# Will this change to a Trainium2 kernel pass its check?

The kernel runs 3 model parts in a row (electra, cnx2, lstm) on the 8 cores of one Trainium2 chip. It is written with Tile and Bass and kept as a source tree under src/, which a build step joins into one file. The check builds it, runs it in the instruction-level simulator with the race detector on, and compares the outputs with a reference. The source before the change passes.

## The change

~~~diff
--- a/src/cnx2/load.py
+++ b/src/cnx2/load.py
@@ -17,7 +17,7 @@
     edge = np.ones((8, WINDOW), np.float32)
     edge[0, :HALO] = 0.0
     edge[7, WINDOW - HALO :] = 0.0
-    out = [whole(kit, "edge", kit.nc.inline_tensor(edge, name="edge_table")[rows(kit.pid, 1), :].to_broadcast([P, WINDOW])), weight(kit, "w_up", 0), weight(kit, "w_down", 0)]
+    out = [whole(kit, "edge", kit.nc.inline_tensor(edge, name="edge_table")[rows(kit.pid(), 1), :].to_broadcast([P, WINDOW])), weight(kit, "w_up", 0), weight(kit, "w_down", 0)]
     return out
 def gains(kit):
     return [whole(kit, f"c_{name}{b}", kit.ins[f"cnx2_{name}{b}"].partition_broadcast(MAIN)) for b in range(BLOCKS) for name in ("g_a", "b_a")]
--- a/src/common/kit.py
+++ b/src/common/kit.py
@@ -12,16 +12,15 @@
         self.tc, self.nc = tc, tc.nc
         self.ins, self.outs = {k: whole(v) for k, v in ins.items()}, [whole(x) for x in outs]
         self.t, self.sb = {}, None
-        self._pid = None
+        self._pid = {}
     def __getattr__(self, name):
         if name.startswith("__"):
             raise AttributeError(name)
         return self.t[name] if name in self.t else self.sb[name]
-    @property
-    def pid(self):
-        if self._pid is None:
-            self._pid = self.nc.sync.partition_id()
-        return self._pid
+    def pid(self, queue="sp"):
+        if queue not in self._pid:
+            self._pid[queue] = {"sp": self.nc.sync, "act": self.nc.scalar}[queue].partition_id()
+        return self._pid[queue]
     def store(self, out, src, engine=None):
         return (engine or self.nc.sync).dma_start(out=out, in_=src, max_dma_last_dim=STORE)
     def tile(self, name):
--- a/src/electra/load.py
+++ b/src/electra/load.py
@@ -12,7 +12,7 @@
     cols.add("b_up", kit.ins["electra_b_up"])
     return cols
 def own_rows(kit):
-    x, dst, pid = kit.ins["electra_x"], kit.x_own, kit.pid
+    x, dst, pid = kit.ins["electra_x"], kit.x_own, kit.pid()
     edge = WINDOW - HALO
     right = (pid * (MAIN // 16) + (FIRST + MAIN) // 16) % (ROWS // 16)
     parts = [
--- a/src/lstm/load.py
+++ b/src/lstm/load.py
@@ -5,8 +5,8 @@
     cols = Columns(kit, "l")
     cols.add("b_mup", kit.ins["lstm_b_mup"])
     return cols
-def mine(kit, gate):
-    return rows(kit.pid * CELLS + gate * DIM, CELLS)
+def mine(kit, gate, queue="sp"):
+    return rows(kit.pid(queue) * CELLS + gate * DIM, CELLS)
 def small(kit):
     ins = kit.ins
     b_in = [(kit.b_in[:, g * CELLS : (g + 1) * CELLS], ins["lstm_b_in"][mine(kit, g)].unsqueeze(0)) for g in range(4)]
@@ -18,11 +18,11 @@
     one = w.rearrange("(r p t) n -> t p r n", r=8, t=GROUPS)
     two = w.rearrange("(j h p t) n -> h t p j n", j=4, h=2, t=GROUPS)
     return [(dst[low, 0:8, :], one[0]), (dst[high, 0:8, :], one[1]), (dst[low, 8:K, :], two[0, 2]), (dst[high, 8:K, :], two[1, 2])]
-def gate_matrix(kit, name, gates, arrange):
+def gate_matrix(kit, name, gates, arrange, queue="sp"):
     w, dst = kit.ins[f"lstm_{name}"], kit.tile(name)
-    return [("sp", dst, arrange(dst[:, :, g * CELLS : (g + 1) * CELLS], w[:, mine(kit, g)])) for g in gates]
-def drive(kit, *gates):
-    return gate_matrix(kit, "w_in", gates, lambda dst, w: [(dst, w.rearrange("(k p) n -> p k n", p=P))])
+    return [(queue, dst, arrange(dst[:, :, g * CELLS : (g + 1) * CELLS], w[:, mine(kit, g, queue)])) for g in gates]
+def drive(kit, *gates, queue="sp"):
+    return gate_matrix(kit, "w_in", gates, lambda dst, w: [(dst, w.rearrange("(k p) n -> p k n", p=P))], queue)
 def back(kit, *gates):
     return gate_matrix(kit, "w_back", gates, by_state)
 def projection(kit):
@@ -35,7 +35,7 @@
 def down(kit):
     return [("sp", kit.w_mdown, [(kit.w_mdown[:], kit.ins["lstm_w_mdown"].rearrange("(k p) n -> p k n", p=P))])]
 def residual(kit, c):
-    src, dst = kit.y1_d[c.start : c.start + c.rows, :].rearrange("p (r c) -> p r c", c=CELLS)[:, rows(kit.pid % 4, 1), :], c.tile(kit, "x_cols")
+    src, dst = kit.y1_d[c.start : c.start + c.rows, :].rearrange("p (r c) -> p r c", c=CELLS)[:, rows(kit.pid() % 4, 1), :], c.tile(kit, "x_cols")
     if not c.narrow:
         return [("sp", dst, [(dst[0 : c.rows, :], src)], [kit.y1_d])]
     n = CELLS // THIRDS
--- a/src/lstm/pipeline.py
+++ b/src/lstm/pipeline.py
@@ -1,4 +1,3 @@
-from src.common import warm
 from src.common.order import follow
 from src.lstm import gates, leave, mlp, norm, project, step
 from src.lstm.chunks import CHUNKS
@@ -7,11 +6,11 @@
     0: [("fill", 1, 0)], 1: [("fill", 1, 1), ("old", 0, 0)], 2: [("fill", 2, 0), ("prepare", 0), ("old", 0, 1)], 3: [("fill", 2, 1), ("prepare", 1), ("old", 0, 2)],
     4: [("project", 0), ("old", 0, 3)], 5: [("fill", 3, 0), ("norm", 0), ("old", 1, 0)], 6: [("turn", 0), ("fill", 3, 1), ("old", 1, 1)], 7: [("up", 0), ("old", 1, 2)],
     8: [("project", 1), ("down", 0, 0), ("old", 1, 3)], 9: [("down", 0, 1), ("down", 0, 2), ("norm", 1)], 10: [("turn", 1), ("prepare", 2), ("prepare", 3), ("total", 0)],
-    11: [("project", 2), ("up", 1), ("spin", 4)],
+    11: [("project", 2), ("up", 1)],
 }
 TAIL = [
-    ("project", 3), ("spin", 3), ("norm", 2), ("down", 1, 0), ("turn", 2), ("store", 0), ("spin", 3), ("norm", 3), ("down", 1, 1), ("down", 1, 2), ("turn", 3), ("up", 2),
-    ("down", 2, 0), ("total", 1), ("down", 2, 1), ("down", 2, 2), ("up", 3), ("down", 3), ("store", 1), ("total", 2), ("total", 3), ("store", 2), ("store", 3),
+    ("project", 3), ("norm", 2), ("down", 1, 0), ("turn", 2), ("store", 0), ("norm", 3), ("down", 1, 1), ("down", 1, 2), ("turn", 3), ("up", 2),
+    ("down", 2, 0), ("down", 2, 1), ("down", 2, 2), ("up", 3), ("down", 3), ("total", 1), ("store", 1), ("total", 2), ("total", 3), ("store", 2), ("store", 3),
 ]
 class Pipeline:
     def __init__(self, kit, work, psum, ex):
@@ -26,8 +25,6 @@
         rows = out.shape[0] // 4
         part = slice(quarter * rows, (quarter + 1) * rows)
         follow(self.kit, self.kit.store(out[part, :], src[part, :]).ins, self.began.ins, "no state is on its way")
-    def spin(self, count):
-        warm.spin(self.kit, self.psum, count)
     def prepare(self, q):
         project.prepare(self.kit, self.psum, CHUNKS[q])
     def project(self, q):
--- a/src/schedule.py
+++ b/src/schedule.py
@@ -39,6 +39,7 @@
 def first_layer(kit, ex, work, psum, stream):
     stream.run(electra_load.first(kit))
     consts.build(kit)
+    kit.pid("act")
     psum.use(one=[0, 1, 2, 3, 4, 5, 6])
     warm.spin(kit, psum, 8)
     columns = [electra_load.vectors(kit), cnx2_load.vectors(kit), lstm_load.vectors(kit)]
@@ -73,7 +74,7 @@
         send(kit, work, psum, ex, b, conv)
         stream.hold(kit.tile(f"h_out{b}")[0:1, 5, 0:16])
         if b == 0:
-            stream.run(lstm_load.drive(kit, 0, 1, 2, 3))
+            stream.run(lstm_load.drive(kit, 0, 1) + lstm_load.drive(kit, 2, 3, queue="act"))
         else:
             stream.run(lstm_load.projection(kit) + lstm_load.down(kit))
         if b == 0:
~~~

## Review

The diff moves the loads of gates 2 and 3 of w_in to a queue named act in src/schedule.py, adds kit.pid("act") to first_layer, and removes the spins from src/lstm/pipeline.py. This read of src/schedule.py asks where first_layer, the stream and the PSUM banks are set, and what surrounds the moved drive loads.

~~~text
$ cat -n src/schedule.py | sed -n '30,108p'
30	        ex.landing_in_dram("y1_d", [384, 768], BF)
31	        for c in CHUNKS[:-2]:
32	            ex.landing_in_dram(f"y2_d{c.q}", [c.rows, DIM], BF)
33	        with ex.open(), tc.manual_schedule(engines=ENGINES):
34	            stream = Stream(kit)
35	            kit.t["pipeline"] = MatmulPipeline(kit, "pipeline")
36	            first_layer(kit, ex, work, psum, stream)
37	            second_layer(kit, ex, work, psum, stream)
38	            third_layer(kit, ex, work, psum, stream)
39	def first_layer(kit, ex, work, psum, stream):
40	    stream.run(electra_load.first(kit))
41	    consts.build(kit)
42	    psum.use(one=[0, 1, 2, 3, 4, 5, 6])
43	    warm.spin(kit, psum, 8)
44	    columns = [electra_load.vectors(kit), cnx2_load.vectors(kit), lstm_load.vectors(kit)]
45	    everyones, own = lstm_load.small(kit)
46	    for c in columns:
47	        stream.run(c.loads("pool"))
48	    stream.run(electra_load.own_rows(kit) + electra_load.rest(kit) + cnx2_load.gains(kit) + everyones + lstm_load.back(kit, 0))
49	    qkv.run(kit, psum)
50	    psum.use(two=[0, 2], mix=[4], turn=[6, 7])
51	    attention.run(kit, work, psum)
52	    psum.use(one=[0, 1, 2, 3, 4, 5, 6])
53	    mix.send(kit, ex)
54	    stream.hold(kit.mix_out[0:1, 0, 0:16])
55	    stream.run(electra_load.last(kit) + cnx2_load.first(kit) + own + lstm_load.back(kit, 1, 2))
56	    for c in columns:
57	        c.turn(psum)
58	    taps.build(kit, 0, range(3))
59	    warm.spin(kit, psum, 6)
60	    mix.run(kit, work, psum)
61	    ffn.up(kit, psum)
62	    taps.build(kit, 0, range(3, 6))
63	    ffn.down(kit, work, psum)
64	    stream.run(cnx2_load.rest(kit))
65	def second_layer(kit, ex, work, psum, stream):
66	    nc = kit.nc
67	    psum.use(one=[0, 1, 2], sum=[3, 6], two=[4], small=[6])
68	    enter.run(kit, psum)
69	    conv = Conv(kit, psum, 0)
70	    for half in HALVES:
71	        conv.run(half)
72	    for b in range(BLOCKS):
73	        send(kit, work, psum, ex, b, conv)
74	        stream.hold(kit.tile(f"h_out{b}")[0:1, 5, 0:16])
75	        if b == 0:
76	            stream.run(lstm_load.drive(kit, 0, 1, 2, 3))
77	        else:
78	            stream.run(lstm_load.projection(kit) + lstm_load.down(kit))
79	        if b == 0:
80	            enter.residual(kit, 0, kit.taken0, 0, WINDOW, masked=True)
81	            taps.build(kit, 1, range(2))
82	            taps.build(kit, 1, range(2, 3), nc.scalar)
83	        else:
84	            down.keep_full(kit, 0, totals)
85	            enter.residual(kit, 1, [kit.x1_full[:, a, :] for a in range(KD)], HALO, MAIN)
86	            for n in PIECES:
87	                tables.build(kit, work, psum, n)
88	                tables.vectors(kit, psum, n)
89	        warm.spin(kit, psum, 6)
90	        up.run(kit, work, psum, b)
91	        down.partial(kit, work, psum, ex, b, None if b else lambda: electra_out.send(kit, ex))
92	        if b == 0:
93	            stream.hold(kit.y_out0[0:1, 0, 5, HALO : HALO + 16])
94	            stream.run(lstm_load.up(kit) + lstm_load.back(kit, 3))
95	        if b == 0:
96	            taps.build(kit, 1, range(3, 5))
97	            taps.build(kit, 1, range(5, 6), nc.scalar)
98	            conv = Conv(kit, psum, 1)
99	        else:
100	            start.run(kit, psum)
101	            for k in range(KIN):
102	                gates.add_up(kit, k)
103	        warm.spin(kit, psum, 7)
104	        for half, totals in down.reduce(kit, psum, b):
105	            if b == 0:
106	                conv.run(half)
107	            else:
108	                cnx2_out.turned(kit, ex, half)
~~~

Lines 74-76 of src/schedule.py show that stream.hold takes 16 elements of h_out0 and then the stream runs lstm_load.drive; within lines 30-108 the banks are set by psum.use at lines 42, 50, 52 and 67. Stream itself was not shown. As Stream(kit) at line 34 is a name from common code, this read asks of src/common/stream.py which queues hold guards and whether a load named act is ordered after it.

~~~text
$ cat -n src/common/stream.py | sed -n '1,60p'
1	RING = 24
2	class Stream:
3	    def __init__(self, kit):
4	        self.kit, self.turn = kit, 0
5	        self.ring = [kit.tc.alloc_semaphore(f"stream{i}") for i in range(RING)]
6	    def load(self, queue, tile, parts, reads=()):
7	        if queue == "pool":
8	            for dst, src in parts:
9	                self.kit.nc.gpsimd.dma_start(out=dst, in_=src)
10	            return
11	        tc, engine = self.kit.tc, {"sp": self.kit.nc.sync, "act": self.kit.nc.scalar}[queue]
12	        sem = self.ring[self.turn % RING]
13	        self.turn += 1
14	        with tc.tile_critical(name=f"load{self.turn}", done={(sem, 16 * len(parts)): [tile, *reads]}):
15	            for dst, src in parts:
16	                engine.dma_start(out=dst, in_=src).then_inc(sem, 16)
17	    def hold(self, sign):
18	        self.kit.nc.sync.dma_start(out=self.kit.held[:], in_=sign)
19	    def run(self, loads):
20	        for one in loads:
21	            self.load(*one)
~~~

Lines 1-18 of src/common/stream.py show that act goes to nc.scalar, that hold at line 18 issues on nc.sync, and that the sp and act loads share a ring of 24 semaphores. Hazards: a ring semaphore reached by sp and act increments at once; w_in memory overwritten under an older tenant; an act load blocking the scalar engine; a bad pid on act; lost waits after the removed spins. From the diff's drive, this read asks how many loads each function gives.

~~~text
$ cat -n src/lstm/load.py | sed -n '1,60p'
1	from src.common.columns import Columns
2	from src.common.kit import P, rows
3	from src.lstm.config import CELLS, DIM, GROUP, GROUPS, K, THIRDS
4	def vectors(kit):
5	    cols = Columns(kit, "l")
6	    cols.add("b_mup", kit.ins["lstm_b_mup"])
7	    return cols
8	def mine(kit, gate):
9	    return rows(kit.pid * CELLS + gate * DIM, CELLS)
10	def small(kit):
11	    ins = kit.ins
12	    b_in = [(kit.b_in[:, g * CELLS : (g + 1) * CELLS], ins["lstm_b_in"][mine(kit, g)].unsqueeze(0)) for g in range(4)]
13	    norm = [(kit.norm8[:, i, :], ins[f"lstm_{name}"].rearrange("(r c) -> r c", r=8)) for i, name in enumerate(("g_m", "b_m", "b_mdown"))]
14	    whole = [(kit.h0, ins["lstm_h0"]), (kit.c0, ins["lstm_c0"]), (kit.l_b_o, ins["lstm_b_o"].unsqueeze(0))]
15	    return [("sp", tile, [(tile[:], src)]) for tile, src in whole] + [("sp", kit.norm8, norm)], [("sp", kit.b_in, b_in)]
16	def by_state(dst, w):
17	    low, high = slice(0, GROUP), slice(GROUP, P)
18	    one = w.rearrange("(r p t) n -> t p r n", r=8, t=GROUPS)
19	    two = w.rearrange("(j h p t) n -> h t p j n", j=4, h=2, t=GROUPS)
20	    return [(dst[low, 0:8, :], one[0]), (dst[high, 0:8, :], one[1]), (dst[low, 8:K, :], two[0, 2]), (dst[high, 8:K, :], two[1, 2])]
21	def gate_matrix(kit, name, gates, arrange):
22	    w, dst = kit.ins[f"lstm_{name}"], kit.tile(name)
23	    return [("sp", dst, arrange(dst[:, :, g * CELLS : (g + 1) * CELLS], w[:, mine(kit, g)])) for g in gates]
24	def drive(kit, *gates):
25	    return gate_matrix(kit, "w_in", gates, lambda dst, w: [(dst, w.rearrange("(k p) n -> p k n", p=P))])
26	def back(kit, *gates):
27	    return gate_matrix(kit, "w_back", gates, by_state)
28	def projection(kit):
29	    return [("sp", kit.l_w_o, by_state(kit.l_w_o[:], kit.ins["lstm_w_o"]))]
30	def up(kit):
31	    one = kit.ins["lstm_w_mup"].rearrange("(r c) n -> c r n", c=CELLS)
32	    two = one[P:CELLS, :, :].rearrange("p (j h) n -> h p j n", h=2)
33	    up = [(kit.w_mup[:, 0:8, :], one[0:P])] + [(kit.w_mup[i * GROUP : (i + 1) * GROUP, 8:K, :], two[i]) for i in range(2)]
34	    return [("sp", kit.w_mup, up)]
35	def down(kit):
36	    return [("sp", kit.w_mdown, [(kit.w_mdown[:], kit.ins["lstm_w_mdown"].rearrange("(k p) n -> p k n", p=P))])]
37	def residual(kit, c):
38	    src, dst = kit.y1_d[c.start : c.start + c.rows, :].rearrange("p (r c) -> p r c", c=CELLS)[:, rows(kit.pid % 4, 1), :], c.tile(kit, "x_cols")
39	    if not c.narrow:
40	        return [("sp", dst, [(dst[0 : c.rows, :], src)], [kit.y1_d])]
41	    n = CELLS // THIRDS
42	    return [("sp", dst, [(dst[j * c.rows : (j + 1) * c.rows, 0:n], src[:, :, j * n : (j + 1) * n]) for j in range(THIRDS)], [kit.y1_d])]
~~~

From the diff's drive and kit.pid, this grep asks where w_in is placed in SBUF, who reads it, and whether any use of kit.pid as a property is left over after it becomes a method.

~~~text
$ grep -rnE 'w_in\b|w_back|\bpid\b|partition_id|\bheld\b|stream\.(run|hold)|\.ring\b' src
src/electra/load.py:15:    x, dst, pid = kit.ins["electra_x"], kit.x_own, kit.pid
src/electra/load.py:17:    right = (pid * (MAIN // 16) + (FIRST + MAIN) // 16) % (ROWS // 16)
src/electra/load.py:19:        (dst[HALO:edge, :], x[rows(pid * MAIN + FIRST, MAIN), :]),
src/electra/load.py:20:        (dst[0:HALO, :], x[rows(pid * MAIN + (FIRST - HALO), HALO), :]),
src/electra/load.py:22:        (dst[WINDOW:OWN, :], x[rows(pid * EXTRA, EXTRA), :]),
src/cnx2/load.py:20:    out = [whole(kit, "edge", kit.nc.inline_tensor(edge, name="edge_table")[rows(kit.pid, 1), :].to_broadcast([P, WINDOW])), weight(kit, "w_up", 0), weight(kit, "w_down", 0)]
src/schedule.py:40:    stream.run(electra_load.first(kit))
src/schedule.py:47:        stream.run(c.loads("pool"))
src/schedule.py:48:    stream.run(electra_load.own_rows(kit) + electra_load.rest(kit) + cnx2_load.gains(kit) + everyones + lstm_load.back(kit, 0))
src/schedule.py:54:    stream.hold(kit.mix_out[0:1, 0, 0:16])
src/schedule.py:55:    stream.run(electra_load.last(kit) + cnx2_load.first(kit) + own + lstm_load.back(kit, 1, 2))
src/schedule.py:64:    stream.run(cnx2_load.rest(kit))
src/schedule.py:74:        stream.hold(kit.tile(f"h_out{b}")[0:1, 5, 0:16])
src/schedule.py:76:            stream.run(lstm_load.drive(kit, 0, 1, 2, 3))
src/schedule.py:78:            stream.run(lstm_load.projection(kit) + lstm_load.down(kit))
src/schedule.py:93:            stream.hold(kit.y_out0[0:1, 0, 5, HALO : HALO + 16])
src/schedule.py:94:            stream.run(lstm_load.up(kit) + lstm_load.back(kit, 3))
src/schedule.py:113:        stream.run(lstm_load.residual(kit, c))
src/common/kit.py:21:    def pid(self):
src/common/kit.py:23:            self._pid = self.nc.sync.partition_id()
src/common/stream.py:5:        self.ring = [kit.tc.alloc_semaphore(f"stream{i}") for i in range(RING)]
src/common/stream.py:12:        sem = self.ring[self.turn % RING]
src/common/stream.py:18:        self.kit.nc.sync.dma_start(out=self.kit.held[:], in_=sign)
src/common/consts.py:12:        Buffer("held", [1, 16], BF, "start", "tail"),
src/lstm/gates.py:5:    kit.nc.vector.tensor_tensor(kit.w_in[:, k, :], kit.w_in[:, k, :], kit.w_in[:, KIN + k, :], ALU.add)
src/lstm/gates.py:14:                out.rearrange("p (r w) -> p r w", r=2), lhsT=gate_columns(kit.w_in[:, k, :], g, t), rhs=x[:, 2 * q : 2 * q + 2, k, :],
src/lstm/gates.py:26:                tiles[g][:, lo : lo + BATCH], lhsT=gate_columns(kit.w_back[:, k, :], g, t), rhs=state, start=i == 0 and t == 0 and k == 0, stop=k == K - 1, skip_group_check=True
src/lstm/plan.py:9:        Buffer("w_back", [P, K, GATES], BF, "start", "steps"),
src/lstm/plan.py:10:        Buffer("w_in", [P, K, GATES], BF, "start", "steps"),
src/lstm/load.py:9:    return rows(kit.pid * CELLS + gate * DIM, CELLS)
src/lstm/load.py:25:    return gate_matrix(kit, "w_in", gates, lambda dst, w: [(dst, w.rearrange("(k p) n -> p k n", p=P))])
src/lstm/load.py:27:    return gate_matrix(kit, "w_back", gates, by_state)
src/lstm/load.py:38:    src, dst = kit.y1_d[c.start : c.start + c.rows, :].rearrange("p (r c) -> p r c", c=CELLS)[:, rows(kit.pid % 4, 1), :], c.tile(kit, "x_cols")
~~~

The grep shows every kit.pid use converted by the diff, w_in placed from start to steps at src/lstm/plan.py:10, and its readers at src/lstm/gates.py lines 5 and 14. Lines 21-25 of src/lstm/load.py show four loads, one part each, on the same tile. This read asks of src/lstm/gates.py, and so of w_in's readers, which engines touch the tile and what orders them after the loads.

~~~text
$ cat -n src/lstm/gates.py | sed -n '1,45p'
1	from src.common.kit import ALU, F32, P
2	from src.lstm.config import BATCH, FILL, GROUPS, K, KIN, gate_columns, state_column
3	TAGS = ("gates_a", "gates_b")
4	def add_up(kit, k):
5	    kit.nc.vector.tensor_tensor(kit.w_in[:, k, :], kit.w_in[:, k, :], kit.w_in[:, KIN + k, :], ALU.add)
6	def open_fill(psum):
7	    return [psum.tile([P, 512], F32, name=tag, tag=tag) for tag in TAGS]
8	def fill(kit, tiles, q, g):
9	    nc, x = kit.nc, kit.y1T_in
10	    for t in range(GROUPS):
11	        out = tiles[g][:, t * FILL * BATCH : (t + 1) * FILL * BATCH]
12	        for k in range(KIN):
13	            nc.tensor.matmul(
14	                out.rearrange("p (r w) -> p r w", r=2), lhsT=gate_columns(kit.w_in[:, k, :], g, t), rhs=x[:, 2 * q : 2 * q + 2, k, :],
15	                start=q > 0 and t == 0 and k == 0, stop=False, skip_group_check=True,
16	            )
17	        nc.tensor.matmul(out, lhsT=gate_columns(kit.b_in[:], g, t), rhs=kit.ones_row[:, 0 : FILL * BATCH], start=False, stop=False, skip_group_check=True)
18	def recur(kit, tiles, i, g):
19	    first = None
20	    for t in range(GROUPS):
21	        lo = (t * FILL + i % FILL) * BATCH
22	        for k in range(K):
23	            col = state_column(k)
24	            state = kit.trail[:, i - 1, col : col + BATCH] if i else kit.h0T[:, k, :]
25	            one = kit.nc.tensor.matmul(
26	                tiles[g][:, lo : lo + BATCH], lhsT=gate_columns(kit.w_back[:, k, :], g, t), rhs=state, start=i == 0 and t == 0 and k == 0, stop=k == K - 1, skip_group_check=True
27	            )
28	            first = first or one
29	    return first
30	def of_step(tiles, i, g):
31	    return tiles[g][:, 0 : GROUPS * FILL * BATCH].rearrange("p (t s b) -> p t s b", t=GROUPS, s=FILL)[:, :, i % FILL, :]
~~~

Those lines show the vector add at line 5 and the tensor matmuls at line 14 reading w_in across the columns of the four gates; the ordering after the loads was not shown there and rests on tile_critical's done map at src/common/stream.py:14. This grep asks in lib where tile_critical is defined and how done, its semaphore counts and repeated use of one semaphore are handled.

~~~text
$ grep -rnE 'def tile_critical|done\b.*(sem|tile)|done: |class .*[Cc]ritical|critical.*(wait|sem)' lib/concourse
(library or docs, not printed)
~~~

The grep pointed to lib/concourse/tile_rust.pyi lines 849-854 for tile_critical and its done map, and to line 1127 for the boundary instructions. This read of lines 845-910 asks how done orders a second section on the same semaphore, whether the section waits on the tile's other accesses, and whether two queues may share a semaphore.

~~~text
$ cat -n lib/concourse/tile_rust.pyi | sed -n '845,910p'
(library or docs, not printed)
~~~

Of tile_critical, those lines show only the signature, so the ordering of a reused semaphore stays open. This grep in docs asks what the text says of the done argument of tile_critical, its counts, its semaphores and which waits the section takes on entry, since the diff puts two of the w_in loads on another queue.

~~~text
$ grep -rnE 'done=|`done`|tile_critical|then_inc' docs
(library or docs, not printed)
~~~

The docs grep pointed to docs/trainium-docs/programming-models/02-tile.md lines 118-160, where sections with done may share a semaphore and counts run from the section's entry. Whether two sections in flight on different engines may share one, and what an overlapping whole-tile load waits on, was not shown. This read of those lines asks both, for the act loads on the ring at src/common/stream.py:12-14.

~~~text
$ cat -n docs/trainium-docs/programming-models/02-tile.md | sed -n '118,176p'
(library or docs, not printed)
~~~

Lines 147-157 say of sections with done= that the listed values are counted from the entry, that an increment of a listed semaphore is held back until the section before it has made its count (line 174 excepts increments from other cores), and that later code which depends on what the body does with a listed tile waits for the tile's value; this closes the shared ring count and the w_in reads at src/lstm/gates.py:5 and 14. The reordered TAIL is left. pipeline.py imports leave before and after the change; this read of src/lstm/leave.py asks what total and store use, and with what tiles.

~~~text
$ cat -n src/lstm/leave.py | sed -n '1,60p'
1	from src.common.kit import ALU, F32, P
2	from src.lstm import tables
3	from src.lstm.chunks import CHUNKS
4	from src.lstm.config import CELLS, DIM
5	def landing(kit, c):
6	    if c is CHUNKS[-1]:
7	        return kit.y1T_in[0 : c.rows].rearrange("p r a t -> p (r a t)")[:, 0:DIM]
8	    if c is CHUNKS[-2]:
9	        return kit.hT_in0[0 : c.rows].rearrange("p r k i -> p (r k i)")[:, 0:DIM]
10	    return c.tile(kit, "y2_d")
11	def total(kit, psum, ex, c):
12	    nc, parts, y2 = kit.nc, c.parts(kit), c.tile(kit, "y2_")
13	    ps = psum.tile([P, 512], F32, name="y2_ps", tag="one")
14	    out = ps[0 : c.rows, 0:CELLS]
15	    nc.tensor.matmul(out, lhsT=kit.tile(f"pick{c.piece}")[:], rhs=kit.norm8[:, 2, :], start=True, stop=False)
16	    for r in range(8):
17	        nc.tensor.matmul(out, lhsT=tables.columns_of(kit, c.piece, r), rhs=parts[:, r * CELLS : (r + 1) * CELLS], start=False, stop=r == 7)
18	    nc.vector.tensor_tensor(y2[:], out, c.tile(kit, "o_in")[:], ALU.add)
19	    ex.gather((landing(kit, c), y2[:], "R (g i) c -> S (R i) (g c)", dict(i=c.piece)))
20	def store(kit, c):
21	    kit.store(kit.outs[2][c.start : c.start + c.rows, :], landing(kit, c), kit.nc.scalar if c is CHUNKS[-1] else None)
~~~

Lines 12-19 of src/lstm/leave.py show total reading c.parts, o_in and columns_of, writing y2 and gathering into landing, with PSUM tag one. The diff moves total of chunk 1 behind down of chunks 2 and 3. This grep asks, in src/lstm, where parts, o_in, y2_ and the landings hT_in0 lie, and whether chunks share them.

~~~text
$ grep -rnE 'parts\b|y_in|o_in|hT_in|"y2_|\bex\.|\.ex\b|follow\(|def (down|up|turn|norm|project|total|tile)\b|psum\.(use|tile)' src/lstm
src/lstm/gates.py:7:    return [psum.tile([P, 512], F32, name=tag, tag=tag) for tag in TAGS]
src/lstm/step.py:21:    ex.gather(
src/lstm/norm.py:4:    nc, v, vectors, n = kit.nc, c.tile(kit, "o_in"), kit.tile(f"vectors{c.piece}"), c.rows
src/lstm/norm.py:10:    ps = psum.tile([P, 512], F32, name="n_ps", tag="one")
src/lstm/norm.py:22:    ps = psum.tile([P, 1024], BF, name="turn_ps", tag="one")
src/lstm/norm.py:30:    ex.gather((c.tile(kit, "hT_in")[:], out[:], "R p k i -> S p R k i"))
src/lstm/start.py:7:    ps = psum.tile([P, 1024], BF, name="turn_ps", tag="one")
src/lstm/start.py:14:    ps = psum.tile([P, 1024], BF, name="turn_ps", tag="one")
src/lstm/tables.py:15:    ps = psum.tile([P, 1024], BF, name="turn_ps", tag="one")
src/lstm/tables.py:20:    ps = psum.tile([P, 512], F32, name="norm8_ps", tag="one")
src/lstm/mlp.py:4:def up(kit, psum, c):
src/lstm/mlp.py:5:    nc, w, h, hid = kit.nc, kit.w_mup, c.tile(kit, "hT_in"), c.tile(kit, "m_hid")
src/lstm/mlp.py:14:def down(kit, psum, ex, c, n):
src/lstm/mlp.py:16:    ps = psum.tile([P, 512], F32, name="mdown_ps", tag="one")
src/lstm/mlp.py:22:        ex.scatter((c.parts(kit), part[0 : c.rows, :], "R (S i) c -> S (R i) c", dict(i=c.piece)))
src/lstm/mlp.py:27:        ps = psum.tile([P, 512], F32, name="mdown_ps", tag="one")
src/lstm/mlp.py:34:    ex.scatter((c.parts(kit), part[rows, 0:WIDTH], "R (n S i) c -> S (R i) (n c)", dict(n=THIRDS, i=c.piece)))
src/lstm/project.py:13:    parts, width = extent(c)
src/lstm/project.py:14:    ps = psum.tile([P, 512], F32, name="proj_ps", tag="one")
src/lstm/project.py:17:    kit.nc.vector.tensor_tensor(c.tile(kit, "rest")[parts, width], ps[parts, width], c.tile(kit, "x_cols")[parts, width], ALU.add)
src/lstm/project.py:19:    nc, (parts, width) = kit.nc, extent(c)
src/lstm/project.py:20:    out = c.tile(kit, "o_out")[parts, width]
src/lstm/project.py:21:    ps = psum.tile([P, 512], F32, name="proj_ps", tag="one")
src/lstm/project.py:26:    nc.vector.tensor_tensor(out, ps[parts, width], c.tile(kit, "rest")[parts, width], ALU.add)
src/lstm/project.py:28:    ex.scatter((c.tile(kit, "o_in")[:], out, form, sizes))
src/lstm/plan.py:38:            Buffer(f"o_in{q}", [c.rows, CELLS], F32, "start", "tail"),
src/lstm/plan.py:39:            Buffer(f"y2_{q}", [c.rows, CELLS], BF, "steps", "tail"),
src/lstm/plan.py:41:            Buffer(f"hT_in{q}", [P, 8, K, c.piece], BF, "start", "tail"),
src/lstm/leave.py:9:        return kit.hT_in0[0 : c.rows].rearrange("p r k i -> p (r k i)")[:, 0:DIM]
src/lstm/leave.py:10:    return c.tile(kit, "y2_d")
src/lstm/leave.py:11:def total(kit, psum, ex, c):
src/lstm/leave.py:12:    nc, parts, y2 = kit.nc, c.parts(kit), c.tile(kit, "y2_")
src/lstm/leave.py:13:    ps = psum.tile([P, 512], F32, name="y2_ps", tag="one")
src/lstm/leave.py:17:        nc.tensor.matmul(out, lhsT=tables.columns_of(kit, c.piece, r), rhs=parts[:, r * CELLS : (r + 1) * CELLS], start=False, stop=r == 7)
src/lstm/leave.py:18:    nc.vector.tensor_tensor(y2[:], out, c.tile(kit, "o_in")[:], ALU.add)
src/lstm/leave.py:19:    ex.gather((landing(kit, c), y2[:], "R (g i) c -> S (R i) (g c)", dict(i=c.piece)))
src/lstm/chunks.py:8:    def parts(self, kit):
src/lstm/chunks.py:10:            return kit.hT_in1[0 : self.rows].rearrange("p r k i -> p (r k i)")[:, 0:DIM]
src/lstm/chunks.py:15:    def tile(self, kit, name):
src/lstm/load.py:30:def up(kit):
(54 lines in all)
~~~

The grep places o_in, y2_ and hT_in in buffers with a number per chunk at src/lstm/plan.py:38-41, and shows that src/lstm/chunks.py:10 lets one chunk's parts lie in hT_in1; where the other chunks' parts lie was not shown. This read of src/lstm/chunks.py asks which chunks share a parts tile that down of chunk 2 or 3 could overwrite before total of chunk 1 has read it.

~~~text
$ cat -n src/lstm/chunks.py | sed -n '1,40p'
1	from src.lstm.config import BATCH, DIM
2	class Chunk:
3	    def __init__(self, q, first, steps):
4	        self.q, self.first, self.steps = q, first, steps
5	        self.rows = steps * BATCH
6	        self.piece = self.rows // 8
7	        self.start = first * BATCH
8	    def parts(self, kit):
9	        if self is CHUNKS[-1]:
10	            return kit.hT_in1[0 : self.rows].rearrange("p r k i -> p (r k i)")[:, 0:DIM]
11	        return kit.tile(f"part_in{self.q}")[0 : self.rows, :]
12	    @property
13	    def narrow(self):
14	        return self.rows == BATCH
15	    def tile(self, kit, name):
16	        return kit.tile(f"{name}{self.q}")
17	CHUNKS = [Chunk(q, first, steps) for q, (first, steps) in enumerate(((0, 4), (4, 4), (8, 3), (11, 1)))]
18	PIECES = sorted({c.piece for c in CHUNKS})
~~~

Lines 8-11 of src/lstm/chunks.py answer that chunks 0 to 2 name their own part_in tiles and chunk 3 uses hT_in1, so no name is shared with chunk 1's parts. The ring count and the w_in reads are closed; whether an act load blocks the scalar engine stays open, and the bytes of part_in at its placement and the semaphores inside ex.scatter and ex.gather were not read and stay open. Does the changed kernel pass the check?

## Verdict

1. The change puts w_in loads for gates 2 and 3 on nc.scalar with an act partition id, removes the pipeline's spins and moves total 1 behind down 3.
2. Ring semaphore: src/common/stream.py:1-16 shares 24 semaphores. Before, sp issued all four w_in loads; now act issues those of gates 2 and 3. By the Tile page, lines 147, 157 and 174, the listed values of a section with done= are counted from its entry, and an increment of a listed semaphore, unless it comes from another core, is held back until the section before it has made its count. Closed.
3. w_in: src/lstm/plan.py:10 holds it from start to steps. Loads write separate gate columns (src/lstm/load.py:23); the readers at src/lstm/gates.py:5 and 14 wait on the listed tile. Closed. The hold at src/common/stream.py:18 is on nc.sync.
4. Partition id: the grep's old property uses are all converted in the diff. Closed.
5. Act blocking: the ring waits point to earlier sections, so a cycle is unlikely; the scalar queue was not listed, so this is weighed as open.
6. Total 1 after down 3 weighs most. Parts are part_in1 for chunk 1, part_in2 for chunk 2 and hT_in1 for chunk 3 (src/lstm/chunks.py:8-11); o_in and y2_ are numbered by chunk (src/lstm/plan.py:38-39). So down of chunks 2 and 3 lands in none of part_in1, o_in1 and y2_1. The bytes of part_in and the exchange's semaphores were not read: open, judged likely safe.

Forecast: passes.

## The check

~~~text
tile_stack_electra_cnx2_lstm.py: 47 modules, 1263 lines
Relative error of output 0 in the simulator: 3.222e-03
Relative error of output 1 in the simulator: 4.457e-03
Relative error of output 2 in the simulator: 5.399e-03
1 passed
~~~

## What the pass rests on

The check printed 1 passed with three relative errors below 6e-3, so the changed kernel passes. The grep before the verdict listed lines 38, 39 and 41 of src/lstm/plan.py, without part_in. This read of src/lstm/plan.py asks how part_in1 and hT_in1 are placed, since the moved total 1 rests on down 3 landing apart from the parts of chunk 1.

~~~text
$ cat -n src/lstm/plan.py | sed -n '1,60p'
1	from src.common.arena import Buffer
2	from src.common.kit import BF, F32, P
3	from src.lstm.chunks import CHUNKS, PIECES
4	from src.lstm.config import BATCH, CELLS, DIM, GATES, HID, K, KH, STEPS, TRAIL, WIDE
5	def buffers():
6	    out = [
7	        Buffer("l_rows", [P, P], BF, "start", "mix"),
8	        Buffer("l_cols", [P, P], F32, "start", "tail"),
9	        Buffer("w_back", [P, K, GATES], BF, "start", "steps"),
10	        Buffer("w_in", [P, K, GATES], BF, "start", "steps"),
11	        Buffer("b_in", [1, GATES], BF, "start", "steps"),
12	        Buffer("h0", [BATCH, DIM], BF, "start", "drive"),
13	        Buffer("c0", [BATCH, CELLS], BF, "start", "drive"),
14	        Buffer("h0T", [P, K, BATCH], BF, "start", "steps"),
15	        Buffer("cell", [P, WIDE], F32, "start", "steps"),
16	        Buffer("zone", [P, STEPS * TRAIL], BF, "start", "tail"),
17	        Buffer("l_w_o", [P, K, CELLS], BF, "enter", "tail"),
18	        Buffer("l_b_o", [1, CELLS], BF, "start", "tail"),
19	        Buffer("w_mup", [P, K, HID], BF, "enter", "tail"),
20	        Buffer("w_mdown", [P, KH, DIM], BF, "enter", "tail"),
21	        Buffer("norm8", [8, 3, CELLS], BF, "start", "tail"),
22	    ]
23	    for n in PIECES:
24	        out += [
25	            Buffer(f"pick{n}", [8, 8 * n], BF, "conv1", "tail"),
26	            Buffer(f"vectors{n}", [8 * n, 2, CELLS], BF, "conv1", "tail"),
27	            Buffer(f"spread{n}", [8 * n, 15 * n], BF, "conv1", "tail"),
28	            Buffer(f"mean{n}", [8 * n, 8 * n], F32, "conv1", "tail"),
29	        ]
30	    out += [Buffer(f"part_in{i}", [P, DIM], BF, "start", "tail") for i in range(len(CHUNKS) - 1)]
31	    for c in CHUNKS:
32	        q = c.q
33	        out += [
34	            Buffer(f"x_cols{q}", [P, CELLS], BF, "drive", "tail"),
35	            Buffer(f"rest{q}", [P, CELLS], F32, "steps", "tail"),
36	            Buffer(f"o_out{q}", [P, CELLS], F32, "steps", "tail"),
37	            Buffer(f"normed{q}", [c.rows, CELLS], BF, "steps", "tail"),
38	            Buffer(f"o_in{q}", [c.rows, CELLS], F32, "start", "tail"),
39	            Buffer(f"y2_{q}", [c.rows, CELLS], BF, "steps", "tail"),
40	            Buffer(f"hT_out{q}", [P, K, c.piece], BF, "steps", "tail"),
41	            Buffer(f"hT_in{q}", [P, 8, K, c.piece], BF, "start", "tail"),
42	            Buffer(f"m_hid{q}", [P, KH, c.rows], BF, "steps", "tail"),
43	            Buffer(f"part_out{q}", [P, DIM], BF, "steps", "tail"),
44	        ]
45	    return out
~~~

Lines 30 and 41 of src/lstm/plan.py give part_in0 to part_in2 and hT_in1 lives from start to tail, so they hold separate bytes in the tail. From ex.scatter at src/lstm/mlp.py:34, this grep asks where src/ defines scatter and gather, and which waits or handshakes guard a landing on bytes still to be read.

~~~text
$ grep -rnE 'def (scatter|gather|landing|open|_|send|exchange|[a-z_]+)\(self.*|wait_inc|handshake|acquire=' src/common
src/common/kit.py:10:    def __init__(self, tc, ins, outs):
src/common/kit.py:16:    def __getattr__(self, name):
src/common/kit.py:20:    def pid(self, queue="sp"):
src/common/kit.py:24:    def store(self, out, src, engine=None):
src/common/kit.py:26:    def tile(self, name):
src/common/arena.py:8:    def __init__(self, name, shape, dtype, born, dies):
src/common/arena.py:36:    def __init__(self, pool, plans):
src/common/arena.py:41:    def __getitem__(self, name):
src/common/stream.py:3:    def __init__(self, kit):
src/common/stream.py:6:    def load(self, queue, tile, parts, reads=()):
src/common/stream.py:17:    def hold(self, sign):
src/common/stream.py:19:    def run(self, loads):
src/common/psum.py:5:    def __init__(self, pool):
src/common/psum.py:7:    def use(self, **rings):
src/common/psum.py:10:    def tile(self, shape, dtype, name, tag):
src/common/columns.py:3:    def __init__(self, kit, name):
src/common/columns.py:8:    def add(self, key, vector):
src/common/columns.py:15:    def loads(self, queue):
src/common/columns.py:17:    def turn(self, psum):
src/common/columns.py:21:    def __call__(self, key, i=0, lo=0, hi=P):
src/common/columns.py:24:    def span(self, key):
src/common/exchange.py:5:    def __init__(self, kit, sems):
src/common/exchange.py:7:    def landing(self, *names):
src/common/exchange.py:9:    def landing_in_dram(self, name, shape, dtype):
src/common/exchange.py:13:    def open(self):
src/common/exchange.py:17:    def _send(self, parts, form):
src/common/exchange.py:21:        self.cc.wait_inc(sem, total, acquire=[part[0] for part in parts])
src/common/exchange.py:22:    def gather(self, *parts):
src/common/exchange.py:24:    def scatter(self, *parts):
src/common/pipeline.py:3:    def __init__(self, kit, name):
src/common/pipeline.py:7:    def run(self, psum, items, reads, writes, depth=3, tag="one"):
~~~

The grep pointed to src/common/exchange.py, where wait_inc at line 21 acquires the landing of each part. This read of that file asks which semaphore each send uses, how its count is formed, and whether a send waits for the readers of the landing on the other cores.

~~~text
$ cat -n src/common/exchange.py | sed -n '1,40p'
1	from contextlib import contextmanager
2	from src.common.kit import CORES
3	GROUP = [list(range(CORES))]
4	class Exchange:
5	    def __init__(self, kit, sems):
6	        self.kit, self.count, self.landings, self.cc = kit, sems, [], None
7	    def landing(self, *names):
8	        self.landings += [self.kit.sb[name] for name in names]
9	    def landing_in_dram(self, name, shape, dtype):
10	        self.kit.t[name] = self.kit.nc.dram_tensor(name, shape, dtype, addr_space="Shared")[:, :]
11	        self.landings.append(self.kit.t[name])
12	    @contextmanager
13	    def open(self):
14	        with self.kit.tc.collective(replica_groups=GROUP, shared_outs=[x[:] for x in self.landings], sems=self.count) as cc:
15	            self.cc, self.free = cc, list(cc.sems)
16	            yield
17	    def _send(self, parts, form):
18	        sem, total = self.free.pop(0), 0
19	        for out, src, pattern, *sizes in parts:
20	            total += self.cc.remote_dma_broadcast_einops(out, src, remote_sem=sem, sizes=sizes[0] if sizes else None, **{form: pattern})
21	        self.cc.wait_inc(sem, total, acquire=[part[0] for part in parts])
22	    def gather(self, *parts):
23	        self._send(parts, "repeat")
24	    def scatter(self, *parts):
25	        self._send(parts, "rearrange")
~~~

Lines 17-21 of src/common/exchange.py answer that each send pops its own semaphore, that the wait acquires the landings of its parts, and that no handshake stands in _send. What orders a sender against landing bytes in use elsewhere was not shown there. Does the kernel fail when chunk 3's parts land in part_in1, whose total the change moved behind down of chunk 3?

The change moves total of chunk 1 behind down of chunk 3, so chunk 1's parts must stay whole while chunk 3's parts arrive. Line 10 of src/lstm/chunks.py guards that by landing chunk 3 in hT_in1. With part_in1 instead, rows 0 to 31 receive two scatters, each on its own semaphore, with no handshake in _send between them. The race detector should likely report the two writes; if it sees none, total 1 should read chunk 3's parts.

~~~diff
--- a/src/lstm/chunks.py
+++ b/src/lstm/chunks.py
@@ -7,7 +7,7 @@
         self.start = first * BATCH
     def parts(self, kit):
         if self is CHUNKS[-1]:
-            return kit.hT_in1[0 : self.rows].rearrange("p r k i -> p (r k i)")[:, 0:DIM]
+            return kit.part_in1[0 : self.rows, :]
         return kit.tile(f"part_in{self.q}")[0 : self.rows, :]
     @property
     def narrow(self):
~~~

Data race: the build likely succeeds and the run ends with a RaceCondition on part_in1, between remote writes of down 1 and down 3 or a read by total 1.

~~~text
tile_stack_electra_cnx2_lstm.py: 47 modules, 1263 lines
E   concourse.bass_interp.WorkerRaceCondition: Worker process crashed during simulation: 1 (exit code 1), 2 (exit code 1), 3 (exit code 1), 4 (exit code 1), 5 (exit code 1), 6 (exit code 1), 7 (exit code 1), 8 (exit code 1)
E   Worker 1 raised bass_rust.RaceCondition: Multi-core race on part_in1_108: prior op issued by core 1, current op issued by core 4 (detected on core 0)
E   WRITE(part_in1_108) without proper synchronization with prior op WRITE(part_in1_108) that updates collective_36_88 to 8, but this WRITE only waited on collective_36_88 >= 0.
E   Prior Instruction I-3256 :  PL RemoteDMABroadcastHostgenTriggerAnt wait:S[Activation_88]>=109 out=[dt.bfloat16@part_in1_108_set:[[1536, 128], [1, 1536]]] in=[dt.bfloat16@part_out1_3212_set:[[1536, 128], [1, 1536]]] contiguous_bytes=3072 remote_sem=137 remote_sem_name=collective_36_88 local_sem_update=SyncUpdate(sync_type='semaphore', id=191, ant_name='DMAHOSTGEN3_88', update_mode='sem-add-imm', update_value=16, update_reg=None) src_stride_d=4194304 src_stride_i=262144 src_stride_j=0 dst_stride_s=4194304 dst_stride_i=262144 dst_stride_j=0 dim_i=16 dim_j=1 dst_shared=False cce=0 cce_dtype=0 replica_group_size=8 port_peer_only=False  layer=timed_kernel
E   Current Instruction I-3409 :  PL RemoteDMABroadcastHostgenTriggerAnt wait:S[Activation_88]>=112 out=[dt.bfloat16@part_in1_108_set:[[1536, 32], [1, 1536]]] in=[dt.bfloat16@part_out3_3386_set:[[1536, 96], [1, 512]]] contiguous_bytes=1024 remote_sem=140 remote_sem_name=collective_39_88 local_sem_update=SyncUpdate(sync_type='semaphore', id=190, ant_name='DMAHOSTGEN2_88', update_mode='sem-add-imm', update_value=16, update_reg=None) src_stride_d=1048576 src_stride_i=8388608 src_stride_j=262144 dst_stride_s=1048576 dst_stride_i=1024 dst_stride_j=262144 dim_i=3 dim_j=4 dst_shared=False cce=0 cce_dtype=0 replica_group_size=8 port_peer_only=False  layer=timed_kernel
E   Prior WRITE AP: PhysicalAccessPattern(ap=[[1536, 16], [1, 1536]], offset=24576, dtype=dt.bfloat16, dynamic_ap_info=None, memref='part_in1_108', memsetref='part_in1_108_set', shape_register=None, bass_ap=None)
E   Current WRITE AP: PhysicalAccessPattern(ap=[[1536, 4], [512, 3], [1, 512]], offset=24576, dtype=dt.bfloat16, dynamic_ap_info=None, memref='part_in1_108', memsetref='part_in1_108_set', shape_register=None, bass_ap=None)
E   Shadow view of prior WRITE:2299
E   Shadow view of current WRITE:2404
E   Prior Instruction Traceback:
E     File "test_sim_stack_electra_cnx2_lstm.py", line 1161, in test_tile_stack_electra_cnx2_lstm
E       _rtest()
E     File "test_sim_stack_electra_cnx2_lstm.py", line 867, in test_tile_stack_electra_cnx2_lstm
E       _ret = tile_stack_electra_cnx2_lstm_kernel(tc, ins, outs)
E     File "src/main.py:6, in tile_stack_electra_cnx2_lstm_kernel
E       schedule__run(tc, ins, outs)
E     File "src/schedule.py:38, in schedule__run
E       schedule__third_layer(kit, ex, work, psum, stream)
E     File "src/schedule.py:115, in schedule__third_layer
E       lstm_pipeline__Pipeline(kit, work, psum, ex).run()
E     File "src/lstm/pipeline.py:53, in run
E       self.emit(lstm_pipeline__TAIL)
E     File "src/lstm/pipeline.py:56, in emit
E       getattr(self, name)(*args)
E     File "src/lstm/pipeline.py:39, in down
E       (lstm_mlp__down if third else lstm_mlp__down_at_once)(self.kit, self.psum, self.ex, lstm_chunks__CHUNKS[q], *third)
E     File "src/lstm/mlp.py:22, in lstm_mlp__down
E       ex.scatter((c.parts(kit), part[0 : c.rows, :], "R (S i) c -> S (R i) c", dict(i=c.piece)))
E     File "src/common/exchange.py:25, in scatter
E       self._send(parts, "rearrange")
E     File "src/common/exchange.py:20, in _send
E       total += self.cc.remote_dma_broadcast_einops(out, src, remote_sem=sem, sizes=sizes[0] if sizes else None, **{form: pattern})
E     File "concourse/tile.py", line 989, in remote_dma_broadcast_einops
E     File "concourse/bass.py", line 830, in remote_dma_broadcast_einops
E   Current Instruction Traceback:
E     File "test_sim_stack_electra_cnx2_lstm.py", line 1161, in test_tile_stack_electra_cnx2_lstm
E       _rtest()
E     File "test_sim_stack_electra_cnx2_lstm.py", line 867, in test_tile_stack_electra_cnx2_lstm
...
E       trigger = self.tc.nc.gpsimd.remote_dma_broadcast_einops(
E     File "concourse/bass.py", line 830, in remote_dma_broadcast_einops
E   (The other workers' errors are in this exception's `raised`, and on stderr.)
1 failed
~~~

## Why

The changed kernel passed. In src/lstm/chunks.py the parts of chunks 0 to 2 lie in part_in0 to part_in2 and those of chunk 3 in hT_in1, so down 3 does not write part_in1, which total 1, now behind it, still reads. With chunk 3 landing in part_in1 instead, the run ended in a RaceCondition: on core 0, core 4's down 3 write met core 1's down 1 write and had waited on collective_36_88 only for >= 0. That race lies between two writes, so it bears out the choice of landing, not the new place of total 1. The runs do not isolate that move, the w_in loads on nc.scalar or the removed spins. In these runs, chunk 3's scatter held when landing in hT_in1 and raced with down 1's scatter when landing in part_in1.

Read before the verdict: src/schedule.py:30-108, src/common/stream.py:1-60, src/lstm/load.py:1-60, src/lstm/gates.py:1-45, lib/concourse/tile_rust.pyi:845-910, docs/trainium-docs/programming-models/02-tile.md:118-176, src/lstm/leave.py:1-60, src/lstm/chunks.py:1-40.
